# Will this change to a Trainium2 kernel pass its check?

The kernel runs 3 model parts in a row (aimv2, helium, llama1b) on the 8 cores of one Trainium2 chip. It is written with Tile and Bass and kept as a source tree under src/, which a build step joins into one file. The check builds it, runs it in the instruction-level simulator with the race detector on, and compares the outputs with a reference. The source before the change passes.

## The change

~~~diff
--- a/src/llama1b/project.py
+++ b/src/llama1b/project.py
@@ -16,10 +16,11 @@
     ss = A.f32(other)[0:16, 0:1]
     n = L.pe.up(nc.tensor.matmul(ss, A["l_s16"][:, :], A["l_ones"][:, :], start=True, stop=True))
     L.pe.hold(nc.scalar, n)
-    n = norms.root(nc, A, L, ss, A["l_rs"][:, :], 2048, config.EPS)
+    norms.root(nc, A, L, ss, A["l_rs"][:, :], 2048, config.EPS)
     R.free(other, L.act)
     bank = R.take(nc.tensor)
-    q = L.pe.up(pe.group(nc, A.f32(bank)[0:16, 0:384], ((A["l_h"][:, j, :], A["l_w"][:, j, :]) for j in range(16))))
+    L.pe.up(pe.group(nc, A.f32(bank)[0:16, 0:384], ((A["l_h"][:, j, :], A["l_w"][:, j, :]) for j in range(16))))
     L.ends(A, pe="l_h l_w l_s16 l_ones", act="l_rs eps")
-    return bank, q, n
+    L.pe.last(A.banks[bank])
+    return bank
 
--- a/src/llama1b/rope.py
+++ b/src/llama1b/rope.py
@@ -1,9 +1,7 @@
 from concourse import mybir
 from src.common import consts, evac
 ALU = mybir.AluOpType
-def turn(nc, A, L, R, bank, q, rs):
-    L.pe.hold(nc.vector, q)
-    L.act.hold(nc.vector, rs)
+def turn(nc, A, L, R, bank):
     psum, a, b = A.f32(bank)[0:16, :], A["l_a"], A["l_b"]
     x = psum[:, 0:320].rearrange("p (h c e) -> p h c e", h=5, c=2)
     def table(name, c):
--- a/src/llama1b/stages.py
+++ b/src/llama1b/stages.py
@@ -25,7 +25,10 @@
         projections.gain(nc, A, L)
 def project(K):
     with K.section("llama1b_project") as (nc, A, L, W, R):
-        rope.turn(nc, A, L, R, *projections.run(nc, A, L, R))
+        K.held = projections.run(nc, A, L, R)
+def turn(K):
+    with K.section("llama1b_rope") as (nc, A, L, W, R):
+        rope.turn(nc, A, L, R, K.held)
 def place(K):
     with K.section("llama1b_place") as (nc, A, L, W, R):
         rope.place(nc, A, L, R, 0)
--- a/src/schedule.py
+++ b/src/schedule.py
@@ -33,30 +33,29 @@
         helium.send(K, 0)
         aimv2.result(K, 0)
         aimv2.result(K, 1)
-        K.warm(8)
+        llama.keys(K, range(8))
+        K.warm(4)
         helium.project(K, 1)
         llama.merge(K)
         llama.gain(K)
-        llama.keys(K, range(0, 4))
         helium.turn(K, 1)
         llama.project(K)
-        llama.keys(K, range(4, 8))
-        K.warm(2)
-        llama.place(K)
         for i in (1, 2):
             helium.scores(K, i)
-        llama.scores(K)
         helium.divide(K, 1)
         helium.turn_weights(K, 1)
+        helium.divide(K, 2)
+        helium.mix(K, 1)
+        helium.turn_weights(K, 2)
+        helium.mix(K, 2)
+        llama.turn(K)
+        llama.place(K)
+        llama.scores(K)
         llama.exponents(K)
-        helium.divide(K, 2)
         llama.pairs(K, "V", (0,))
         llama.divide(K)
-        helium.mix(K, 1)
-        helium.turn_weights(K, 2)
         llama.turn_weights(K)
         llama.pairs(K, "V", (1,))
-        helium.mix(K, 2)
         llama.mix(K)
         helium.output(K, 0)
         store(K, outs[0][:, :].rearrange("(i p) n -> p i n", p=128), K.A["a_y0A"][:, :, :])
~~~

## Review

The change splits llama.project from a new turn section and moves keys, place and scores. Which stages does src/schedule.py run, in what order, and what surrounds the edited block?

~~~text
$ cat -n src/schedule.py | sed -n '1,75p'
1	from src.aimv2 import config as a_config
2	from src.aimv2 import stages as aimv2
3	from src.common import consts, kit
4	from src.helium import config as h_config
5	from src.helium import stages as helium
6	from src.llama1b import config as l_config
7	from src.llama1b import stages as llama
8	def run(tc, ins, outs):
9	    K = kit.Kit(tc, ins, (consts.TENSORS, a_config.TENSORS, h_config.TENSORS, l_config.TENSORS))
10	    with K.exchanges():
11	        aimv2.attention(K)
12	        llama.constants(K)
13	        aimv2.output(K)
14	        aimv2.first_up(K)
15	        aimv2.down(K, 0, 0)
16	        aimv2.down(K, 0, 1)
17	        aimv2.second_up(K)
18	        aimv2.last_loads(K)
19	        aimv2.down(K, 1, 0)
20	        aimv2.down(K, 1, 1)
21	        K.warm(12)
22	        helium.project(K, 0)
23	        helium.turn(K, 0)
24	        helium.scores(K, 0)
25	        helium.divide(K, 0)
26	        aimv2.rows(K, 0)
27	        helium.turn_weights(K, 0)
28	        helium.mix(K, 0)
29	        aimv2.close(K)
30	        aimv2.rows(K, 1)
31	        llama.pairs(K, "K")
32	        helium.scout(K)
33	        helium.send(K, 0)
34	        aimv2.result(K, 0)
35	        aimv2.result(K, 1)
36	        K.warm(8)
37	        helium.project(K, 1)
38	        llama.merge(K)
39	        llama.gain(K)
40	        llama.keys(K, range(0, 4))
41	        helium.turn(K, 1)
42	        llama.project(K)
43	        llama.keys(K, range(4, 8))
44	        K.warm(2)
45	        llama.place(K)
46	        for i in (1, 2):
47	            helium.scores(K, i)
48	        llama.scores(K)
49	        helium.divide(K, 1)
50	        helium.turn_weights(K, 1)
51	        llama.exponents(K)
52	        helium.divide(K, 2)
53	        llama.pairs(K, "V", (0,))
54	        llama.divide(K)
55	        helium.mix(K, 1)
56	        helium.turn_weights(K, 2)
57	        llama.turn_weights(K)
58	        llama.pairs(K, "V", (1,))
59	        helium.mix(K, 2)
60	        llama.mix(K)
61	        helium.output(K, 0)
62	        store(K, outs[0][:, :].rearrange("(i p) n -> p i n", p=128), K.A["a_y0A"][:, :, :])
63	        store_block(K, outs, 0)
64	        llama.output(K)
65	        helium.output(K, 1)
66	        helium.output(K, 2)
67	        store_block(K, outs, 1)
68	        llama.total(K)
69	        store_block(K, outs, 2)
70	        store(K, outs[2][:, :], K.A["l_y2"][:, :])
71	def store(K, out, src):
72	    with K.tc.If(K.pid == 0):
73	        K.nc.sync.dma_start(out=out, in_=src)
74	def store_block(K, outs, i):
75	    store(K, outs[1][i * 128:(i + 1) * 128, :], K.A[f"h_y1A{i}"][:, :, :].rearrange("p r n -> p (r n)"))
~~~

The schedule lists stages in order; the edited block is lines 36 to 59, with helium.scores, divide and mix now between llama.project and llama.turn. Which files make up src/, so that the bank allocator, the semaphore ledger and the helium stages can be opened next?

~~~text
$ wc -l src/*
    1 src/NAME
   38 src/aimv2/attend.py
   39 src/aimv2/close.py
   26 src/aimv2/config.py
   52 src/aimv2/front.py
   31 src/aimv2/loads.py
   43 src/aimv2/mlp.py
   35 src/aimv2/norm.py
   51 src/aimv2/output.py
   25 src/aimv2/qkv.py
  111 src/aimv2/stages.py
  206 src/build.py
   35 src/common/arena.py
   31 src/common/consts.py
    3 src/common/dtypes.py
    7 src/common/evac.py
   52 src/common/exchange.py
   30 src/common/kit.py
   35 src/common/lanes.py
   11 src/common/layout.py
   22 src/common/norms.py
   17 src/common/pe.py
   15 src/common/ring.py
   14 src/common/softmax.py
   27 src/common/stream.py
   16 src/helium/angles.py
   59 src/helium/attend.py
   17 src/helium/config.py
   21 src/helium/fold.py
   17 src/helium/loads.py
   24 src/helium/output.py
   29 src/helium/qkv.py
   25 src/helium/rope.py
   44 src/helium/stages.py
   34 src/llama1b/cache.py
   15 src/llama1b/config.py
   22 src/llama1b/loads.py
   29 src/llama1b/mix.py
   37 src/llama1b/output.py
   24 src/llama1b/project.py
   47 src/llama1b/rope.py
   34 src/llama1b/scores.py
   53 src/llama1b/stages.py
   14 src/main.py
   75 src/schedule.py
 1593 total
~~~

src/common holds lanes.py, ring.py, kit.py and arena.py. How do helium stages use K.held between the two halves of the split?

~~~text
$ cat -n src/helium/stages.py | sed -n '1,44p'
1	from src.helium import attend as attention
2	from src.helium import output as projection
3	from src.helium import qkv, rope
4	def project(K, p):
5	    with K.section(f"helium_qkv{p}") as (nc, A, L, W, R):
6	        for first in (0, 2):
7	            qkv.pair(nc, A, L, R, p, first, "dve" if first else "act")
8	        L.ends(A, pe=f"a_uT{p} h_fq h_fk h_fv", act="h_qb", dve="h_qb")
9	def turn(K, p):
10	    with K.section(f"helium_rope{p}") as (nc, A, L, W, R):
11	        rope.turn(nc, A, L, R, p, (0, 0))
12	        qkv.values(nc, A, L, R, p, 0)
13	        L.ends(A, pe="h_qb consts", act="h_v", dve="h_qb h_t2 h_qr h_csT")
14	def scores(K, i):
15	    with K.section(f"helium_scores{i}") as (nc, A, L, W, R):
16	        attention.exponents(nc, A, L, R, i, attention.scores(nc, A, L, R, i, 0))
17	        L.ends(A, pe="h_qr consts", act=f"h_p{i} h_stat{i}", dve=f"h_stat{i}")
18	def divide(K, i):
19	    with K.section(f"helium_divide{i}") as (nc, A, L, W, R):
20	        attention.divide(nc, A, L, i)
21	        L.ends(A, dve=f"h_p{i} h_stat{i}")
22	def turn_weights(K, i):
23	    with K.section(f"helium_turn{i}") as (nc, A, L, W, R):
24	        attention.turn(nc, A, L, R, i, 0)
25	        L.ends(A, pe=f"h_p{i} consts", act=f"h_pT{i}", dve=f"h_pT{i}" if i == 2 else "")
26	def mix(K, i):
27	    with K.section(f"helium_mix{i}") as (nc, A, L, W, R):
28	        attention.mix(nc, A, L, R, i, (0, 0), i == 0)
29	        L.ends(A, pe=f"h_v h_pT{i}")
30	    if i == 0:
31	        K.X.move(K.A["h_scoutA"][:, :, :, :], K.A["h_scout"][:, :, :], repeat="R p h t -> S p R h t")
32	    else:
33	        send(K, i)
34	def send(K, i):
35	    K.X.move(K.A[f"h_mixA{i}"][:, :, :, :], K.A[f"h_mix{i}"][:, :, :], repeat="R p h t -> S p R h t")
36	def scout(K):
37	    with K.section("helium_scout") as (nc, A, L, W, R):
38	        projection.scout(nc, A, L, R)
39	    K.X.move(K.A["h_x3A"][:, :, :, :], K.A["h_x3"][:, :, :], repeat="R p n t -> S p R n t")
40	def output(K, i):
41	    with K.section(f"helium_output{i}") as (nc, A, L, W, R):
42	        projection.block(nc, A, L, R, i)
43	    y1 = K.A[f"h_y1A{i}"]
44	    K.X.to_first(y1[:, :, :], lambda r: [(y1[:, r, :], K.A[f"h_y1{i}"][:, :])])
~~~

The helium stages shown do not touch K.held; project, turn, scores, divide, turn_weights and mix each open a section and call L.ends per engine. How do the lanes count up, hold, last and ends, since the change drops two holds and adds L.pe.last on a bank?

~~~text
$ cat -n src/common/lanes.py | sed -n '1,35p'
1	from contextlib import contextmanager
2	class Lane:
3	    def __init__(self, home, name):
4	        self.home, self.sem, self.n, self.seen = home, home.tc.alloc_semaphore(name), 0, {}
5	    def up(self, ins, by=1):
6	        ins.then_inc(self.sem, by)
7	        self.n += by
8	        return self.n
9	    def hold(self, engine, n):
10	        if n > self.seen.get(engine.engine, 0):
11	            engine.wait_ge(self.sem, n)
12	            self.seen[engine.engine] = n
13	    def last(self, *tensors):
14	        self.home.done.setdefault((self.sem, self.n), []).extend(t[:] for t in tensors)
15	class Lanes:
16	    def __init__(self, tc, loads):
17	        self.tc, self.done = tc, None
18	        self.pe, self.act, self.dve, self.pool = (Lane(self, n) for n in ("pe", "act", "dve", "pool"))
19	        self.loads = [Lane(self, f"load{i}") for i in range(loads)]
20	    def ends(self, A, **names):
21	        for lane, text in names.items():
22	            if text:
23	                getattr(self, lane).last(*(A[name] for name in text.split()))
24	    @contextmanager
25	    def section(self, name):
26	        lanes = [self.pe, self.act, self.dve, self.pool, *self.loads]
27	        for lane in lanes:
28	            lane.n, lane.seen = 0, {}
29	        self.done = {}
30	        with self.tc.tile_critical(name=name, done=self.done):
31	            yield
32	            for lane in lanes:
33	                if lane.n:
34	                    self.done.setdefault((lane.sem, lane.n), [])
35	        self.done = None
~~~

Each section is a tile_critical with a done map. The stages do not show how K.section is built, so this asks what kit.py does at the start and end of a section, and whether it adds barriers, criticals or waits.

~~~text
$ cat -n src/common/kit.py | sed -n '1,30p'
1	from contextlib import contextmanager
2	from concourse.mybir import EngineType as E
3	from src.common import arena, consts, exchange, lanes, pe, ring, stream
4	RECEIVED = ("a_mixS", "a_hmT0", "a_hmT1", "a_rp00", "a_rp01", "a_rp10", "a_rp11", "a_uT0", "a_uT1", "a_y0A", "h_x20", "h_x21", "h_scoutA", "h_x3A",
5	            "h_mixA0", "h_mixA1", "h_mixA2", "h_y1A0", "h_y1A1", "h_y1A2", "l_rp")
6	class Kit:
7	    def __init__(self, tc, ins, tables):
8	        self.tc, self.nc, self.ins = tc, tc.nc, ins
9	        self.A = arena.Arena(self.nc)
10	        self.A.plan(*tables)
11	        self.table = self.nc.inline_tensor(consts.table(), "consts")
12	        self.L = lanes.Lanes(tc, 12)
13	        self.W, self.R = stream.Stream(self.nc, self.A, self.L), ring.Ring(self.A, range(7))
14	        self.X, self.pid, self.held = None, None, None
15	    @contextmanager
16	    def exchanges(self):
17	        ordered = {E.PE, E.DVE, E.Pool, E.SP}
18	        self.nc.gpsimd.memset(self.A["l_rp"][:, :], 0.0)
19	        with self.tc.manual_schedule(engines=ordered), exchange.opened(self.tc, [self.A[n][:] for n in RECEIVED], 48) as self.X:
20	            yield
21	    def warm(self, count):
22	        with self.section("warm") as (nc, A, L, W, R):
23	            pe.warm(nc, A, L, count)
24	    @contextmanager
25	    def section(self, name):
26	        with self.L.section(name):
27	            self.W.open()
28	            self.R.open()
29	            self.A.ready.clear()
30	            yield self.nc, self.A, self.L, self.W, self.R
~~~

The bank ring is still unread, so this asks how ring.py hands out banks by take and free, and what a freed bank waits for before the next user.

~~~text
$ cat -n src/common/ring.py | sed -n '1,15p'
1	class Ring:
2	    def __init__(self, A, banks):
3	        self.A, self.banks, self.at, self.credit = A, banks, 0, {}
4	    def open(self):
5	        self.credit = {}
6	    def take(self, engine):
7	        bank = self.banks[self.at % len(self.banks)]
8	        self.at += 1
9	        if bank in self.credit:
10	            lane, n = self.credit.pop(bank)
11	            lane.hold(engine, n)
12	        return bank
13	    def free(self, bank, lane):
14	        self.credit[bank] = (lane, lane.n)
15	        lane.last(self.A.banks[bank])
~~~

The ring hands out 7 banks by a running counter with no check that a bank is still live, and the credit is cleared per section. What does project.py take and leave, so the bank now held across helium sections can be followed?

~~~text
$ cat -n src/llama1b/project.py | sed -n '1,24p'
1	from concourse import mybir
2	from src.common import norms, pe
3	from src.llama1b import config
4	ALU = mybir.AluOpType
5	ACT = mybir.ActivationFunctionType
6	X = mybir.AxisListType.X
7	def gain(nc, A, L):
8	    x = A["h_x3A"][:, :, :, :].rearrange("q r n b -> q (r n) b")
9	    L.dve.up(nc.vector.tensor_tensor(out=A["l_h"][:, :, :], in0=x, in1=A["l_g"][:, :].unsqueeze(2).to_broadcast((128, 16, 16)), op=ALU.mult))
10	    s = L.act.up(nc.scalar.activation(out=A["l_sq"][:, :, :], in_=x, func=ACT.Square))
11	    L.act.hold(nc.vector, s)
12	    L.dve.up(nc.vector.tensor_reduce(out=A["l_s16"][:, :], in_=A["l_sq"][:, :, :].rearrange("p j b -> p b j"), axis=X, op=ALU.add))
13	    L.ends(A, act="h_x3A l_sq", dve="h_x3A l_h l_g l_sq l_s16")
14	def run(nc, A, L, R):
15	    other = R.take(nc.tensor)
16	    ss = A.f32(other)[0:16, 0:1]
17	    n = L.pe.up(nc.tensor.matmul(ss, A["l_s16"][:, :], A["l_ones"][:, :], start=True, stop=True))
18	    L.pe.hold(nc.scalar, n)
19	    n = norms.root(nc, A, L, ss, A["l_rs"][:, :], 2048, config.EPS)
20	    R.free(other, L.act)
21	    bank = R.take(nc.tensor)
22	    q = L.pe.up(pe.group(nc, A.f32(bank)[0:16, 0:384], ((A["l_h"][:, j, :], A["l_w"][:, j, :]) for j in range(16))))
23	    L.ends(A, pe="l_h l_w l_s16 l_ones", act="l_rs eps")
24	    return bank, q, n
~~~

The other half of the split decides what reads the held bank, so this asks which engines read the bank and l_rs in rope.turn, what the holds guarded and when the bank is freed.

~~~text
$ cat -n src/llama1b/rope.py | sed -n '1,47p'
1	from concourse import mybir
2	from src.common import consts, evac
3	ALU = mybir.AluOpType
4	def turn(nc, A, L, R, bank, q, rs):
5	    L.pe.hold(nc.vector, q)
6	    L.act.hold(nc.vector, rs)
7	    psum, a, b = A.f32(bank)[0:16, :], A["l_a"], A["l_b"]
8	    x = psum[:, 0:320].rearrange("p (h c e) -> p h c e", h=5, c=2)
9	    def table(name, c):
10	        return A[name][:, c, :].unsqueeze(1).to_broadcast((16, 5, 32))
11	    for c in range(2):
12	        L.dve.up(nc.vector.scalar_tensor_tensor(out=a[:, :, c, :], in0=x[:, :, c, :], scalar=A["l_rs"][:, :], in1=table("l_cos", c),
13	                                                op0=ALU.mult, op1=ALU.mult))
14	        n = L.dve.up(nc.vector.scalar_tensor_tensor(out=b[:, :, c, :], in0=x[:, :, 1 - c, :], scalar=A["l_rs"][:, :],
15	                                                    in1=table("l_sin", c), op0=ALU.mult, op1=ALU.mult))
16	    v = L.dve.up(nc.vector.tensor_scalar(out=A["l_v"][:, :], in0=psum[:, 320:384], scalar1=A["l_rs"][:, :], scalar2=None, op0=ALU.mult))
17	    R.free(bank, L.dve)
18	    L.dve.hold(nc.vector, n)
19	    n = L.dve.up(nc.vector.tensor_tensor(out=A["l_qk"][:, :, :], in0=a[:, :, :, :].rearrange("p h c e -> p h (c e)"),
20	                                         in1=b[:, :, :, :].rearrange("p h c e -> p h (c e)"), op=ALU.add))
21	    L.ends(A, dve="l_a l_b l_rs l_cos l_sin l_qk l_v")
22	def place(nc, A, L, R, at):
23	    one = consts.get(A, "ident", 16)[:, 0:16]
24	    L.dve.hold(nc.tensor, at)
25	    bank = R.take(nc.tensor)
26	    ps = A.f32(bank)[0:64, :]
27	    for g in range(5):
28	        last = nc.tensor.matmul(ps[:, g * 16:(g + 1) * 16], A["l_qk"][:, g, :], one, start=True, stop=True)
29	    n = L.pe.up(last)
30	    other = R.take(nc.tensor)
31	    vx = A.f32(other)[0:64, 0:64]
32	    v = L.pe.up(nc.tensor.matmul(vx, consts.get(A, "rep", 16), A["l_v"][:, :], start=True, stop=True))
33	    heads = ps[:, 0:64].rearrange("p (g b two) -> p b g two", g=4, two=2)
34	    L.pe.hold(nc.vector, n)
35	    for par in range(2):
36	        rows = slice(64 * par, 64 * par + 64)
37	        block = A["l_Q"][rows, :].rearrange("p (a b) -> p a b", b=72)[:, :, 4 * par:4 * par + 4]
38	        L.dve.up(nc.vector.tensor_copy(out=block, in_=heads[:, :, :, par]))
39	    for par in range(2):
40	        n = L.dve.up(nc.vector.tensor_copy(out=A["l_kn"][64 * par:64 * par + 64, :], in_=ps[:, 64 + par:80:2]))
41	    R.free(bank, L.dve)
42	    L.pe.hold(nc.scalar, v)
43	    evac.copy(nc, L, "act", A["l_vx"][:, :, :], vx.unsqueeze(1).to_broadcast((64, 2, 64)))
44	    R.free(other, L.act)
45	    L.pe.last(A["l_qk"], A["l_v"], A["consts"])
46	    L.act.last(A["l_vx"])
47	    L.dve.last(A["l_Q"], A["l_kn"])
~~~

The takes between the two halves must be counted, so this asks how many banks helium's scores, turn and mix take for blocks 1 and 2, and where each take stands.

~~~text
$ cat -n src/helium/attend.py | sed -n '1,59p'
1	from concourse import mybir
2	from src.common import consts, evac, pe
3	ALU = mybir.AluOpType
4	ACT = mybir.ActivationFunctionType
5	X = mybir.AxisListType.X
6	def scores(nc, A, L, R, i, at):
7	    L.dve.hold(nc.tensor, at)
8	    n, tok, out = (i + 1) * 128, slice(i * 128, (i + 1) * 128), []
9	    for h in range(2):
10	        bank = R.take(nc.tensor)
11	        s = A.f32(bank)
12	        nc.tensor.matmul(s[:, 0:n], A["h_qr"][:, 1 + h, tok], A["h_qr"][:, 0, 0:n], start=True, stop=False)
13	        last = nc.tensor.matmul(s[:, tok], consts.get(A, "ident"), consts.get(A, "mask"), start=False, stop=True)
14	        out.append((bank, L.pe.up(last)))
15	    return out
16	def exponents(nc, A, L, R, i, banks):
17	    n, st = (i + 1) * 128, A[f"h_stat{i}"]
18	    for h, (bank, at) in enumerate(banks):
19	        s = A.f32(bank)[:, 0:n]
20	        L.pe.hold(nc.vector, at)
21	        m = L.dve.up(nc.vector.tensor_reduce(out=st[:, 0, h:h + 1], in_=s, axis=X, op=ALU.max, negate=True))
22	        L.dve.last(A.banks[bank])
23	        L.dve.hold(nc.scalar, m)
24	        L.act.up(nc.scalar.activation(out=A[f"h_p{i}"][:, h, :], in_=s, func=ACT.Exp, bias=st[:, 0, h:h + 1],
25	                                      accum_out=st[:, 1, h:h + 1]))
26	        R.free(bank, L.act)
27	def divide(nc, A, L, i):
28	    st = A[f"h_stat{i}"]
29	    r = L.dve.up(nc.vector.reciprocal(out=st[:, 2, :], in_=st[:, 1, :]))
30	    L.dve.hold(nc.vector, r)
31	    for h in range(2):
32	        p = A[f"h_p{i}"][:, h, :]
33	        L.dve.up(nc.vector.tensor_scalar(out=p, in0=p, scalar1=st[:, 2, h:h + 1], scalar2=None, op0=ALU.mult))
34	def turn(nc, A, L, R, i, at):
35	    L.dve.hold(nc.tensor, at)
36	    m, out = 2 * (i + 1), A[f"h_pT{i}"][:, :, :, :].rearrange("p j h t -> p (j h t)")
37	    for a in range(0, m, 4):
38	        blocks, bank = range(a, min(a + 4, m)), R.take(nc.tensor)
39	        n = L.pe.up(pe.turn(nc, [A.f32(bank)[:, (c - a) * 128:(c - a + 1) * 128] for c in blocks],
40	                            [A[f"h_p{i}"][:, c % 2, (c // 2) * 128:(c // 2) * 128 + 128] for c in blocks], consts.get(A, "ident")))
41	        on = "dve" if a else "act"
42	        L.pe.hold(nc.vector if a else nc.scalar, n)
43	        evac.copy(nc, L, on, out[:, a * 128:blocks[-1] * 128 + 128], A.f32(bank)[:, 0:len(blocks) * 128])
44	        R.free(bank, L.dve if a else L.act)
45	    return L.act.n, L.dve.n
46	def mix(nc, A, L, R, i, at, scout):
47	    L.act.hold(nc.tensor, at[0])
48	    L.dve.hold(nc.tensor, at[1])
49	    bank = R.take(nc.tensor)
50	    out = A.f32(bank)[:, 0:256].rearrange("p (h t) -> p h t", h=2)
51	    n = L.pe.up(pe.group(nc, out, ((A["h_v"][:, j, :], A[f"h_pT{i}"][:, j, :, :]) for j in range(i + 1))))
52	    on, lane = ("dve", L.dve) if scout else ("act", L.act)
53	    L.pe.hold(nc.vector if scout else nc.scalar, n)
54	    if scout:
55	        L.dve.up(nc.vector.tensor_copy(out=A["h_scout"][:, :, :], in_=out[:, :, 1:32:2]))
56	        L.dve.last(A["h_scout"])
57	    evac.copy(nc, L, on, A[f"h_mix{i}"][:, :, :], out)
58	    R.free(bank, lane)
59	    lane.last(A[f"h_mix{i}"])
~~~

On attend.py lines 10, 38 and 49, scores, turn and mix take banks while the held bank waits for rope.py line 17 to free it. The 7-bank count looks reached in turn_weights 2. The PE groups and the warm-up decide whether other instructions touch the ring or the bank outside it, so this asks what pe.group, pe.turn and pe.warm write.

~~~text
$ cat -n src/common/pe.py | sed -n '1,17p'
1	SPARE = 7
2	def group(nc, out, pairs):
3	    pairs = list(pairs)
4	    for n, (lhsT, rhs) in enumerate(pairs):
5	        last = nc.tensor.matmul(out, lhsT, rhs, start=n == 0, stop=n == len(pairs) - 1)
6	    return last
7	def turn(nc, outs, ins, ident):
8	    for out, src in zip(outs, ins):
9	        last = nc.tensor.matmul(out, src, ident, start=True, stop=True)
10	    return last
11	def warm(nc, A, L, count):
12	    zeros = A["zeros"]
13	    out = A.f32(SPARE).rearrange("p (a b) -> p a b", a=4)
14	    for _ in range(count):
15	        last = nc.tensor.matmul(out, zeros[:, :], zeros[:, :].unsqueeze(1).to_broadcast((128, 4, 128)), start=True, stop=True)
16	    L.pe.up(last)
17	    L.pe.last(zeros, A.banks[SPARE])
~~~

pe.warm writes bank 7 outside the ring. Ordering between sections rests on the done map given to tile_critical, whose meaning is not yet read. Which page of docs explains done=?

~~~text
$ grep -rnE 'done=|done map|`done`|tile_critical' docs
(library or docs, not printed)
~~~

The docs search pointed to 02-tile.md lines 118 to 160 on critical sections. Which accesses of later sections wait, per listed tensor?

~~~text
$ cat -n docs/trainium-docs/programming-models/02-tile.md | sed -n '116,166p'
(library or docs, not printed)
~~~

By 02-tile.md, in a section with done= Tile holds a body instruction behind prior work on its own operands, and holds later code that needs what the body did with a listed tile until that tile's value is reached, so dropped holds may be covered between sections. The ring count is worked through: two scores sections, turn 1, mix 1 and the first take of turn 2 use 7 banks. Does the check end in a mismatch of llama's output?

## Verdict

1. The change leaves the q/k/v projection in a ring bank B across helium sections; rope.turn read and freed it in the same section before.
2. Dropped holds: by 02-tile.md, later code that depends on what a done= section did with a listed tile is held until the listed value. project.py lists bank B on pe and l_rs on act, so DVE waits for both.
3. Bank life, the heaviest risk: ring.py line 7 counts modulo 7 and line 9 checks only the section's credit, so a live bank is not skipped. After B, attend.py line 10 takes 2 for scores 1 and 2 for scores 2, line 38 takes 1 for turn 1 (m=4), line 49 takes 1 for mix 1; that is 6. The first take of turn 2 (m=6) is the seventh, B again.
4. pe.turn writes four 128-column transposes of h_p2 over B. Tile orders that write after the projection and rope.turn after it, so no race: rope.turn scales and rotates attention weights as q, k and v. The bank is written and the values are likely finite. Llama's output is wrong.

Forecast: wrong values.

## The check

~~~text
tile_stack_aimv2_helium_llama1b.py: 43 modules, 1432 lines
Relative error of output 0 in the simulator: 3.955e-03
Relative error of output 1 in the simulator: 6.541e-03
Relative error of output 2 in the simulator: 1.844e-01
E   AssertionError: relative error 1.843778e-01 > 2e-2 in output 2
E   assert 0.18437775213706956 < 0.02
1 failed
~~~

## Finding the cause

The run failed on output 2 alone, relative error 1.844e-01, as the bank count foretold; outputs 0 and 1 stayed near 4e-03 and 7e-03. Which lines of src/ use pe.SPARE, the warm-up or bank 7, and could the held projection live there?

~~~text
$ grep -rnE 'SPARE|warm\(|banks\[|range\(7\)|f32\([0-9]|bf16\(' src
src/aimv2/stages.py:34:    K.warm(12)
src/aimv2/stages.py:39:        pe.warm(nc, A, L, 2)
src/aimv2/stages.py:52:        pe.warm(nc, A, L, 34)
src/aimv2/stages.py:75:        pe.warm(nc, A, L, 6)
src/aimv2/stages.py:78:        pe.warm(nc, A, L, 2)
src/aimv2/mlp.py:14:    L.pe.hold(nc.scalar, banks[0][1])
src/aimv2/mlp.py:15:    n = L.act.up(nc.scalar.activation(out=sil, in_=A.f32(banks[0][0])[0:w, 0:256], func=ACT.Silu))
src/aimv2/mlp.py:16:    R.free(banks[0][0], L.act)
src/aimv2/mlp.py:17:    L.pe.hold(nc.vector, banks[1][1])
src/aimv2/mlp.py:19:    n = L.dve.up(nc.vector.tensor_tensor(out=A[f"a_hid{h}"][0:w, m, :], in0=sil, in1=A.f32(banks[1][0])[0:w, 0:256], op=ALU.mult))
src/aimv2/mlp.py:20:    R.free(banks[1][0], L.dve)
src/aimv2/front.py:5:    pe.warm(nc, A, L, 9)
src/aimv2/front.py:11:    pe.warm(nc, A, L, 2)
src/aimv2/front.py:46:        pe.warm(nc, A, L, 1)
src/aimv2/attend.py:10:    L.dve.last(A.banks[bank])
src/schedule.py:21:        K.warm(12)
src/schedule.py:37:        K.warm(4)
src/common/kit.py:13:        self.W, self.R = stream.Stream(self.nc, self.A, self.L), ring.Ring(self.A, range(7))
src/common/kit.py:21:    def warm(self, count):
src/common/kit.py:23:            pe.warm(nc, A, L, count)
src/common/arena.py:33:        return self.banks[b][:, :]
src/common/arena.py:34:    def bf16(self, b):
src/common/arena.py:35:        return self.banks[b][:, :].bitcast(BF)
src/common/ring.py:7:        bank = self.banks[self.at % len(self.banks)]
src/common/ring.py:15:        lane.last(self.A.banks[bank])
src/common/pe.py:1:SPARE = 7
src/common/pe.py:11:def warm(nc, A, L, count):
src/common/pe.py:13:    out = A.f32(SPARE).rearrange("p (a b) -> p a b", a=4)
src/common/pe.py:17:    L.pe.last(zeros, A.banks[SPARE])
src/llama1b/project.py:24:    L.pe.last(A.banks[bank])
src/llama1b/scores.py:12:    L.pe.last(A["l_Q"], A["l_kn"], A["l_KT"], A.banks[new], A.banks[old])
src/llama1b/scores.py:19:    L.dve.last(A.banks[old])
src/helium/attend.py:22:        L.dve.last(A.banks[bank])
~~~

The schedule of the changed kernel is now in src/, so this asks whether any warm section stands between llama.project and llama.turn there.

~~~text
$ cat -n src/schedule.py | sed -n '30,62p'
30	        aimv2.rows(K, 1)
31	        llama.pairs(K, "K")
32	        helium.scout(K)
33	        helium.send(K, 0)
34	        aimv2.result(K, 0)
35	        aimv2.result(K, 1)
36	        llama.keys(K, range(8))
37	        K.warm(4)
38	        helium.project(K, 1)
39	        llama.merge(K)
40	        llama.gain(K)
41	        helium.turn(K, 1)
42	        llama.project(K)
43	        for i in (1, 2):
44	            helium.scores(K, i)
45	        helium.divide(K, 1)
46	        helium.turn_weights(K, 1)
47	        helium.divide(K, 2)
48	        helium.mix(K, 1)
49	        helium.turn_weights(K, 2)
50	        helium.mix(K, 2)
51	        llama.turn(K)
52	        llama.place(K)
53	        llama.scores(K)
54	        llama.exponents(K)
55	        llama.pairs(K, "V", (0,))
56	        llama.divide(K)
57	        llama.turn_weights(K)
58	        llama.pairs(K, "V", (1,))
59	        llama.mix(K)
60	        helium.output(K, 0)
61	        store(K, outs[0][:, :].rearrange("(i p) n -> p i n", p=128), K.A["a_y0A"][:, :, :])
62	        store_block(K, outs, 0)
~~~

This asks what project.py lines 14 to 24 hold now.

~~~text
$ cat -n src/llama1b/project.py | sed -n '10,26p'
10	    s = L.act.up(nc.scalar.activation(out=A["l_sq"][:, :, :], in_=x, func=ACT.Square))
11	    L.act.hold(nc.vector, s)
12	    L.dve.up(nc.vector.tensor_reduce(out=A["l_s16"][:, :], in_=A["l_sq"][:, :, :].rearrange("p j b -> p b j"), axis=X, op=ALU.add))
13	    L.ends(A, act="h_x3A l_sq", dve="h_x3A l_h l_g l_sq l_s16")
14	def run(nc, A, L, R):
15	    other = R.take(nc.tensor)
16	    ss = A.f32(other)[0:16, 0:1]
17	    n = L.pe.up(nc.tensor.matmul(ss, A["l_s16"][:, :], A["l_ones"][:, :], start=True, stop=True))
18	    L.pe.hold(nc.scalar, n)
19	    norms.root(nc, A, L, ss, A["l_rs"][:, :], 2048, config.EPS)
20	    R.free(other, L.act)
21	    bank = R.take(nc.tensor)
22	    L.pe.up(pe.group(nc, A.f32(bank)[0:16, 0:384], ((A["l_h"][:, j, :], A["l_w"][:, j, :]) for j in range(16))))
23	    L.ends(A, pe="l_h l_w l_s16 l_ones", act="l_rs eps")
24	    L.pe.last(A.banks[bank])
25	    return bank
~~~

The greps showed pe.SPARE, bank 7, written in pe.warm alone, and the schedule has K.warm at lines 21 and 37, both ahead of llama.project at line 42. The ring covers range(7). Does the check pass when the held projection sits in bank 7?

The message names output 2, the llama output, with relative error 1.844e-01 above 2e-2. project.py line 21 takes a ring bank B, and the new llama.turn at schedule.py line 51 reads it nine takes later. ring.py line 7 counts modulo 7 without regard to live banks: scores 1 and 2 take 4, turn_weights 1 takes 1, mix 1 takes 1, and the first take of turn_weights 2 is the seventh, B again. Its pe.turn writes transposes of h_p2 over q, k and v, and rope.turn then scales and rotates those. Ordering is kept by the done map, so nothing raced. The change set it off by holding the bank across schedule.py lines 43 to 50.

~~~diff
--- a/src/llama1b/project.py
+++ b/src/llama1b/project.py
@@ -18,7 +18,7 @@
     L.pe.hold(nc.scalar, n)
     norms.root(nc, A, L, ss, A["l_rs"][:, :], 2048, config.EPS)
     R.free(other, L.act)
-    bank = R.take(nc.tensor)
+    bank = pe.SPARE
     L.pe.up(pe.group(nc, A.f32(bank)[0:16, 0:384], ((A["l_h"][:, j, :], A["l_w"][:, j, :]) for j in range(16))))
     L.ends(A, pe="l_h l_w l_s16 l_ones", act="l_rs eps")
     L.pe.last(A.banks[bank])
~~~

The kernel should build and run without a race report, because the projection in bank 7 is ordered after warm and before rope.turn by the done lists. Output 2 likely falls to an error below 2e-2, and outputs 0 and 1 stay near 4e-03 and 7e-03.

~~~text
tile_stack_aimv2_helium_llama1b.py: 43 modules, 1432 lines
Relative error of output 0 in the simulator: 3.955e-03
Relative error of output 1 in the simulator: 6.541e-03
Relative error of output 2 in the simulator: 7.869e-03
1 passed
~~~

## Why

In the changed source, llama's q, k and v are left in a ring bank taken at project.py line 21 until llama.turn reads it, with eight helium sections in between. Ring.take in ring.py counts modulo 7 and looks only at credits of the current section. Scores 1 and 2, turn_weights 1 and mix 1 take six banks; the first take of turn_weights 2 is the seventh and returns the held bank, where pe.turn writes transposes of h_p2. Output 2 failed at 1.844e-01; with project.py's take replaced by pe.SPARE, it passed at 7.869e-03. The patch also shifts later ring takes by one, and neither run names the overwriting take.

In these versions output 2 passed when the q/k/v bank was read with no ring take in between or lay outside the ring, and failed when a ring bank was read after nine later takes.

Read before the verdict: src/schedule.py:1-75, src/helium/stages.py:1-44, src/common/lanes.py:1-35, src/common/kit.py:1-30, src/common/ring.py:1-15, src/llama1b/project.py:1-24, src/llama1b/rope.py:1-47, src/helium/attend.py:1-59, src/common/pe.py:1-17, docs/trainium-docs/programming-models/02-tile.md:116-166.
